# Will this change to a Trainium2 kernel pass its check?

The kernel runs 3 model parts in a row (pythia1b, helium, granmoe) on the 8 cores of one Trainium2 chip. It is written with Tile and Bass and kept as a source tree under src/, which a build step joins into one file. The check builds it, runs it in the instruction-level simulator with the race detector on, and compares the outputs with a reference. The source before the change passes.

## The change

~~~diff
--- a/src/common/exchange.py
+++ b/src/common/exchange.py
@@ -12,6 +12,11 @@
         self.slot += 1
         inc = self.cc.remote_dma_broadcast_einops(dst, src, remote_sem=sem, **pattern)
         self.cc.wait_inc(sem, inc, acquire=[dst])
+    def probe(self, dst, src):
+        sem = self.cc.sems[self.slot]
+        self.slot += 1
+        inc = self.cc.remote_dma_broadcast_einops(dst, src, remote_sem=sem, repeat="R p t -> S p R t")
+        self.cc.wait_inc(sem, inc, acquire=[dst], block_collective=True)
     def scatter_parts(self, dst, src):
         self.send(dst, src, rearrange="R p S t -> S p R t")
     def gather_tiles(self, dst, src):
--- a/src/schedule.py
+++ b/src/schedule.py
@@ -2,6 +2,7 @@
 from src.common.exchange import Exchange
 from src.common.kernel import Kernel
 from src.common.order import Section, wait
+from src.common.names import BF
 from src.granmoe import keys, load as granmoe_load, mix as granmoe_mix, norm as granmoe_norm, output, project as granmoe_project
 from src.granmoe import rotation, scores as granmoe_scores
 from src.granmoe.plan import Plan as GranmoePlan
@@ -18,7 +19,8 @@
     targets = [*k.py.recv[LATE], *k.py.recv[EARLY], *k.py.y, k.he.last_recv, k.gr.recv, k.he.all_rows, k.py.all_rows[EARLY]]
     drams = [k.he.recv_dram[:, :, :, :], k.py.all_rows[LATE][:, :, :]]
     with tc.manual_schedule():
-        k.x = Exchange(k, [t[:] for t in targets] + drams, 14)
+        k.pd = [k.nc.dram_tensor(f"probe{i}", [128, 8, 2], BF) for i in range(3)]
+        k.x = Exchange(k, [t[:] for t in targets] + drams + [t[:, :, :] for t in k.pd], 15)
         first_rows(k)
         attention_and_late_rows(k)
         late_exchange(k)
@@ -30,6 +32,7 @@
 def first_rows(k):
     weights = load.weights(k)
     setup.early(k)
+    k.x.probe(k.pd[0][:, :, :], k.ones[:, 0:2])
     with Section(k) as s:
         load.rows(k, s)
         k.stream.batch(s, k.small[0], k.vectors[0].loads(), k.nc.scalar)
@@ -39,6 +42,7 @@
     load.residual(k)
     project.emit(k)
     rotation.emit(k)
+    k.x.probe(k.pd[1][:, :, :], k.py.v[:, 0, 0:2])
 def attention_and_late_rows(k):
     p = k.py
     with Section(k) as s:
~~~

## Review

The diff adds Exchange.probe, a list k.pd of three DRAM tensors, a larger semaphore count of 15, and two probe calls in src/schedule.py. This look reads the hunk's first file, src/common/exchange.py: how are the semaphores allotted by slot, how does send wait, and what does the constructor do with the list of targets and the number 14?

~~~text
$ cat -n src/common/exchange.py | sed -n '1,60p'
1	ALL = [list(range(8))]
2	class Exchange:
3	    def __init__(self, k, targets, slots):
4	        self.k = k
5	        self.guard = k.tc.collective(replica_groups=ALL, shared_outs=targets, sems=slots)
6	        self.cc = self.guard.__enter__()
7	        self.slot = 0
8	    def close(self):
9	        self.guard.__exit__(None, None, None)
10	    def send(self, dst, src, **pattern):
11	        sem = self.cc.sems[self.slot]
12	        self.slot += 1
13	        inc = self.cc.remote_dma_broadcast_einops(dst, src, remote_sem=sem, **pattern)
14	        self.cc.wait_inc(sem, inc, acquire=[dst])
15	    def scatter_parts(self, dst, src):
16	        self.send(dst, src, rearrange="R p S t -> S p R t")
17	    def gather_tiles(self, dst, src):
18	        self.send(dst, src, repeat="R p t -> S p R t")
19	    def gather_rows(self, dst, src):
20	        self.send(dst, src, repeat="R p t f -> S p t (R f)")
~~~

Semaphores are taken as cc.sems[self.slot] with slot rising by one per send, and the constructor passes slots to tc.collective as sems and the targets as shared_outs. The diff has two probe calls yet raises slots by one, 14 to 15, and allots three DRAM tensors. This look, at the second file of the diff, asks: how many sends follow in src/schedule.py, and in which order do the stages run?

~~~text
$ cat -n src/schedule.py | sed -n '1,80p'
1	from src.common import rows, setup
2	from src.common.exchange import Exchange
3	from src.common.kernel import Kernel
4	from src.common.order import Section, wait
5	from src.granmoe import keys, load as granmoe_load, mix as granmoe_mix, norm as granmoe_norm, output, project as granmoe_project
6	from src.granmoe import rotation, scores as granmoe_scores
7	from src.granmoe.plan import Plan as GranmoePlan
8	from src.helium import down as helium_down, fold as helium_fold, gate, load as helium_load, norm as helium_norm
9	from src.helium.plan import Plan as HeliumPlan
10	from src.pythia1b import down, fold, load, mix, norm, project, scores, tables, up
11	from src.pythia1b.config import EARLY, LATE
12	from src.pythia1b.plan import Plan as PythiaPlan
13	EVEN, ODD = range(0, 16, 2), range(1, 16, 2)
14	def run(tc, ins, outs):
15	    k = Kernel(tc, ins, outs)
16	    setup.place(k)
17	    k.py, k.he, k.gr = PythiaPlan(k), HeliumPlan(k), GranmoePlan(k)
18	    targets = [*k.py.recv[LATE], *k.py.recv[EARLY], *k.py.y, k.he.last_recv, k.gr.recv, k.he.all_rows, k.py.all_rows[EARLY]]
19	    drams = [k.he.recv_dram[:, :, :, :], k.py.all_rows[LATE][:, :, :]]
20	    with tc.manual_schedule():
21	        k.x = Exchange(k, [t[:] for t in targets] + drams, 14)
22	        first_rows(k)
23	        attention_and_late_rows(k)
24	        late_exchange(k)
25	        helium(k)
26	        granmoe(k)
27	        ends(k)
28	        k.x.close()
29	    k.arena.close()
30	def first_rows(k):
31	    weights = load.weights(k)
32	    setup.early(k)
33	    with Section(k) as s:
34	        load.rows(k, s)
35	        k.stream.batch(s, k.small[0], k.vectors[0].loads(), k.nc.scalar)
36	        k.stream.batch(s, k.small[1], k.vectors[1].loads() + load.angles(k) + granmoe_load.angles(k), k.nc.sync)
37	        k.stream.run(s, weights)
38	        norm.emit(k, s)
39	    load.residual(k)
40	    project.emit(k)
41	    rotation.emit(k)
42	def attention_and_late_rows(k):
43	    p = k.py
44	    with Section(k) as s:
45	        k.stream.run(s, helium_load.gate_up(k, 0))
46	        scores.emit(k, s)
47	        up.tiles(k, s, LATE, (0, 1))
48	        mix.turn(k, s, LATE)
49	        up.tiles(k, s, LATE, (2,))
50	        mix.values(k, s, LATE)
51	        up.tiles(k, s, LATE, (3,))
52	        mix.turn(k, s, EARLY)
53	        up.tiles(k, s, LATE, (4,))
54	        mix.values(k, s, EARLY)
55	        up.tiles(k, s, LATE, (5, 6, 7))
56	        s.frees(k.mark["scores"], p.q, p.k)
57	    with Section(k) as s:
58	        tables.residual(k, s)
59	    for j, which in enumerate((EVEN, ODD)):
60	        with Section(k) as s:
61	            down.tiles(k, s, LATE, which)
62	        k.x.scatter_parts(p.recv[LATE][j][:], p.part[LATE][j][:])
63	def late_exchange(k):
64	    p = k.py
65	    with Section(k) as s:
66	        up.tiles(k, s, EARLY, (0, 1, 2))
67	        fold.tile(k, s, LATE, 0)
68	    k.x.gather_tiles(p.y[0][:], p.own[LATE][0][:])
69	    with Section(k) as s:
70	        fold.tile(k, s, LATE, 1)
71	    k.x.gather_tiles(p.y[1][:], p.own[LATE][1][:])
72	    with Section(k) as s:
73	        up.tiles(k, s, EARLY, (3, 4, 5, 6, 7))
74	        rows.turn(k, s, p.own[LATE], p.rows[LATE])
75	def helium(k):
76	    with Section(k) as s:
77	        gains = helium_norm.gains(k, s)
78	        wait(k.nc.sync, gains[8])
79	        k.stream.run(s, helium_load.gate_up(k, 1))
80	        gate.emit(k, s, gains, helium_norm.squares(k, s), range(4))
~~~

Lines 62, 68 and 71 of src/schedule.py hold sends before line 80, and the close is at line 28; the total was not shown there. This look, from the slot counter in src/common/exchange.py, asks for every use of k.x, of k.ones, and of the tile p.v that the second probe reads, together with where their setup stands.

~~~text
$ grep -rnE 'k\.x\b|\.ones\b|(py|p)\.v\b|self\.v\b|\.slot\b|scatter_parts|gather_(tiles|rows)|block_collective' src
src/schedule.py:21:        k.x = Exchange(k, [t[:] for t in targets] + drams, 14)
src/schedule.py:28:        k.x.close()
src/schedule.py:62:        k.x.scatter_parts(p.recv[LATE][j][:], p.part[LATE][j][:])
src/schedule.py:68:    k.x.gather_tiles(p.y[0][:], p.own[LATE][0][:])
src/schedule.py:71:    k.x.gather_tiles(p.y[1][:], p.own[LATE][1][:])
src/schedule.py:91:    k.x.send(k.he.last_recv[:], k.he.last[:], repeat="R p d t -> S p R d t")
src/schedule.py:95:    k.x.send(k.he.recv_dram[:, :, :, :], k.he.part[:], rearrange="R p (S a) t -> S p R a t")
src/schedule.py:98:    k.x.gather_rows(p.all_rows[LATE][:, :, :], p.rows[LATE][:])
src/schedule.py:101:    k.x.scatter_parts(p.recv[EARLY][0][:], p.part[EARLY][0][:])
src/schedule.py:116:    k.x.scatter_parts(p.recv[EARLY][1][:], p.part[EARLY][1][:])
src/schedule.py:123:    k.x.send(k.gr.recv[:], k.gr.part[:], repeat="R p n -> S p R n")
src/schedule.py:126:    k.x.gather_rows(k.he.all_rows[:], k.he.rows[:])
src/schedule.py:135:    k.x.gather_rows(p.all_rows[EARLY][:], p.rows[EARLY][:])
src/common/setup.py:7:    k.ones = place("const", 256, "ones", [P, P], BF, (0, 10))
src/common/setup.py:18:    nc.vector.memset(k.ones[:], 1.0)
src/common/rms.py:7:        inst = nc.tensor.matmul(out, lhsT=k.use(k.ones)[:], rhs=sq, start=first and i == 0, stop=last and i == len(squares) - 1)
src/common/exchange.py:7:        self.slot = 0
src/common/exchange.py:11:        sem = self.cc.sems[self.slot]
src/common/exchange.py:12:        self.slot += 1
src/common/exchange.py:15:    def scatter_parts(self, dst, src):
src/common/exchange.py:17:    def gather_tiles(self, dst, src):
src/common/exchange.py:19:    def gather_rows(self, dst, src):
src/pythia1b/mix.py:27:        pairs = [(p.v[0:n, j, m * P:(m + 1) * P], p.pt[half][0:n, j, :]) for j, n in key_tiles(half)]
src/pythia1b/mix.py:32:    s.frees(done, p.v, p.pt[half])
src/pythia1b/project.py:31:    return done, evacuate.copy(k, nc.scalar, bank, done, p.v[:, i, :], bank.f[:, 0:256])
src/pythia1b/project.py:63:        s.frees(there, p.v)
src/pythia1b/plan.py:27:        self.v = a("att", 8448, "v", [P, 3, 256], BF, (2, 4))
src/granmoe/mix.py:22:            v = p.v[j][0:n, 2 * i:2 * i + 2, :].rearrange("p b e -> p (b e)")
src/granmoe/mix.py:31:    s.frees(done, p.pt, *p.v)
src/granmoe/project.py:29:    new = k.stream.load(s, p.v[2], p.v[2][64:65, :, :], p.vn[:])
src/granmoe/plan.py:14:        self.v = [a("att", 5376 + 3072 * j, f"g_v{j}", [P, 24, 64], BF, (5, 9)) for j in range(3)]
~~~

The grep lists eleven send sites at lines 62, 68, 71, 91, 95, 98, 101, 116, 123, 126 and 135 of src/schedule.py, with line 62 in a loop of two; k.ones is memset at line 18 of setup.py on nc.vector and p.v is written at line 31 of pythia1b/project.py and freed at line 63. This look reads the rest of src/schedule.py: are any of the later sends in loops, and what follows the last one?

~~~text
$ cat -n src/schedule.py | sed -n '81,140p'
81	    with Section(k) as s:
82	        gate.emit(k, s, None, None, range(4, 7))
83	        keys.pad(k, s)
84	        k.stream.run(s, helium_load.down(k))
85	        k.stream.run(s, granmoe_load.cache(k, "k"))
86	        k.stream.run(s, granmoe_load.projections(k))
87	        k.stream.run(s, granmoe_load.cache(k, "v"))
88	        k.stream.run(s, granmoe_load.output(k))
89	    with Section(k) as s:
90	        helium_down.tiles(k, s, range(8))
91	    k.x.send(k.he.last_recv[:], k.he.last[:], repeat="R p d t -> S p R d t")
92	    with Section(k) as s:
93	        helium_down.tiles(k, s, range(8, 16))
94	        output.zeros(k, s)
95	    k.x.send(k.he.recv_dram[:, :, :, :], k.he.part[:], rearrange="R p (S a) t -> S p R a t")
96	def granmoe(k):
97	    p = k.py
98	    k.x.gather_rows(p.all_rows[LATE][:, :, :], p.rows[LATE][:])
99	    with Section(k) as s:
100	        down.tiles(k, s, EARLY, EVEN)
101	    k.x.scatter_parts(p.recv[EARLY][0][:], p.part[EARLY][0][:])
102	    with Section(k) as s:
103	        mark = k.stream.load(s, k.he.recv, k.he.recv[:], k.he.recv_dram[:, :, :, :])
104	        s.frees(mark, k.he.recv_dram)
105	        keys.pairs(k, s, range(12))
106	        down.tiles(k, s, EARLY, ODD[:3])
107	        h, squared = granmoe_norm.rows(k, s)
108	        down.tiles(k, s, EARLY, ODD[3:4])
109	        root = granmoe_norm.root(k, s, squared)
110	        there = granmoe_project.emit(k, s, h, root)
111	        down.tiles(k, s, EARLY, ODD[4:5])
112	        new = granmoe_project.turn(k, s, there)
113	        down.tiles(k, s, EARLY, ODD[5:6])
114	        there = granmoe_scores.emit(k, s)
115	        down.tiles(k, s, EARLY, ODD[6:8])
116	    k.x.scatter_parts(p.recv[EARLY][1][:], p.part[EARLY][1][:])
117	    with Section(k) as s:
118	        there = granmoe_mix.turn(k, s, there)
119	        marks = [helium_fold.tile(k, s, 0)]
120	        there = granmoe_mix.values(k, s, there, new)
121	        marks.append(helium_fold.tile(k, s, 1))
122	        output.project(k, s, there)
123	    k.x.send(k.gr.recv[:], k.gr.part[:], repeat="R p n -> S p R n")
124	    with Section(k) as s:
125	        rows.turn(k, s, k.he.own, k.he.rows, *marks)
126	    k.x.gather_rows(k.he.all_rows[:], k.he.rows[:])
127	    rows.store(k, k.nc.sync, p.all_rows[LATE], k.outs[0], 192)
128	def ends(k):
129	    p = k.py
130	    with Section(k) as s:
131	        fold.tile(k, s, EARLY, 0)
132	    with Section(k) as s:
133	        there = fold.tile(k, s, EARLY, 1)
134	        rows.turn(k, s, p.own[EARLY], p.rows[EARLY], there)
135	    k.x.gather_rows(p.all_rows[EARLY][:], p.rows[EARLY][:])
136	    with Section(k) as s:
137	        output.finish(k, s)
138	    k.nc.scalar.dma_start(out=k.outs[2][:, :], in_=k.gr.rows[:])
139	    rows.store(k, k.nc.sync, k.he.all_rows, k.outs[1], 0)
140	    rows.store(k, k.nc.sync, p.all_rows[EARLY], k.outs[0], 0)
~~~

The grep pointed to p.v at lines 31 and 63 of src/pythia1b/project.py, which the second probe reads right after project.emit and rotation.emit. This look asks: which engine and order write p.v, and what is s.frees at line 63 told to wait on?

~~~text
$ cat -n src/pythia1b/project.py | sed -n '1,66p'
1	from src.common import evacuate, matmul
2	from src.common.names import ACT, ALU, P
3	from src.common.order import Section, wait
4	from src.pythia1b import rotary, tables
5	from src.pythia1b.config import K, ROWS, SCALE
6	def affine(k, out, gain, bias, c, engine=None):
7	    nc, p = k.nc, k.py
8	    if engine is nc.scalar:
9	        return k.act.up(engine.activation(out=out[:, c, :], in_=p.xt[:, c, :], func=ACT.Identity, bias=k.col(bias, c), scale=k.col(gain, c)))
10	    return k.dve.up(nc.vector.tensor_scalar(out=out[:, c, :], in0=p.xt[:, c, :], scalar1=k.col(gain, c), scalar2=k.col(bias, c), op0=ALU.mult, op1=ALU.add))
11	def side(k, s, name, m, marks=None):
12	    nc, p = k.nc, k.py
13	    w, out = (p.w_k, p.k) if name == "k" else (p.w_q, p.q)
14	    bank = k.banks.next(s)
15	    wait(nc.tensor, bank.free)
16	    for c in range(K):
17	        wait(nc.tensor, marks and marks[c])
18	        inst = nc.tensor.matmul(bank.f[:, 0:ROWS], lhsT=w[:, c, m * P:(m + 1) * P], rhs=p.ha[:, c, :], start=c == 0, stop=c == K - 1)
19	    done = k.pe.up(inst)
20	    column = k.col("pythia1b_b_" + name, m)
21	    if name == "k":
22	        evacuate.add_column(k, nc.scalar, bank, done, out[:, m, :], bank.f[:, 0:ROWS], column)
23	    else:
24	        evacuate.add_then_scale(k, bank, done, out[:, m, :], bank.f[:, 0:ROWS], column, SCALE)
25	    return done, bank.free
26	def values(k, s, i):
27	    nc, p = k.nc, k.py
28	    bank = k.banks.next(s)
29	    pairs = [(p.ha[:, c, i * P:(i + 1) * P], p.w_v[:, c, :]) for c in range(K)]
30	    done = matmul.group(k, bank, bank.f[:, 0:256], pairs)
31	    return done, evacuate.copy(k, nc.scalar, bank, done, p.v[:, i, :], bank.f[:, 0:256])
32	def emit(k):
33	    p = k.py
34	    with Section(k) as s:
35	        there = k.vectors[0].turn(s)
36	        wait(k.nc.vector, there)
37	        wait(k.nc.scalar, there)
38	        ready = [affine(k, p.ha, "pythia1b_g_a", "pythia1b_b_a", c, k.nc.scalar if c % 3 == 2 else k.nc.vector) for c in range(K)]
39	        there = k.vectors[1].turn(s)
40	        wait(k.nc.vector, there)
41	        wait(k.nc.scalar, there)
42	        for c in range(K):
43	            hm = affine(k, p.hm, "pythia1b_g_m", "pythia1b_b_m", c)
44	        _, k0 = side(k, s, "k", 0, ready)
45	        done_k, k1 = side(k, s, "k", 1)
46	        wait(k.nc.vector, tables.angles(k, s))
47	        _, q0 = side(k, s, "q", 0)
48	        turned_k = rotary.turn(k, s, p.k, k0)
49	        done_q, q1 = side(k, s, "q", 1)
50	        values(k, s, 0)
51	        turned_q = rotary.turn(k, s, p.q, q0)
52	        values(k, s, 1)
53	        done, there = values(k, s, 2)
54	        s.frees(hm, p.xt, p.hm)
55	        s.frees(ready[14], p.xt)
56	        s.frees(done, p.ha, p.w_v)
57	        s.frees(done_k, p.w_k)
58	        s.frees(done_q, p.w_q)
59	        s.frees(k1, p.k)
60	        s.frees(turned_k, p.k)
61	        s.frees(turned_q, p.q, p.cos, p.sin, p.turn)
62	        s.frees(q1, p.q)
63	        s.frees(there, p.v)
64	        s.frees(done, k.swap)
~~~

Lines 62 to 135 of src/schedule.py hold twelve sends, of which only the site at 62 loops, so two probes make fourteen of fifteen slots and the index cannot overrun. In project.py, values evacuates p.v on nc.scalar and line 63 hands only the third mark to s.frees. Opened hazards: probe reads of k.ones and p.v before their writes, a blocked queue, and unwritten DRAM. What do Section and frees in src/common/order.py wait on or release?

~~~text
$ cat -n src/common/order.py | sed -n '1,60p'
1	class Count:
2	    def __init__(self, tc, name):
3	        self.name, self.sem = name, tc.alloc_semaphore(name)
4	        self.n = 0
5	        self.entry = 0
6	        self.seen = {}
7	    def up(self, inst, after=None, by=1):
8	        if after is not None and after[1] > after[0].entry:
9	            inst.wait_op(after[0].sem, after[1] - after[0].entry, "sem-ge")
10	        inst.then_inc(self.sem, by)
11	        self.n += by
12	        return self, self.n
13	def wait(engine, *marks):
14	    for mark in marks:
15	        if mark is None:
16	            continue
17	        count, value = mark
18	        if value > count.entry and value > count.seen.get(engine, 0):
19	            engine.wait_ge(count.sem, value - count.entry)
20	            count.seen[engine] = value
21	class Section:
22	    def __init__(self, k):
23	        self.k, self.done, self.last, self.constants = k, {}, {}, {}
24	    def __enter__(self):
25	        for count in self.k.counts:
26	            count.entry = count.n
27	            count.seen = {}
28	        self.guard = self.k.tc.tile_critical(done=self.done)
29	        self.guard.__enter__()
30	        self.banks = {}
31	        self.k.section = self
32	        return self
33	    def frees(self, mark, *tensors):
34	        count, value = mark
35	        assert value > count.entry, "a mark from before this section"
36	        for t in tensors:
37	            before = self.last.get((t.name, count.name))
38	            self.last[t.name, count.name] = (count, max(value, before[1] if before else 0), t)
39	    def __exit__(self, *exc):
40	        if exc[0] is None:
41	            for bank in self.banks.values():
42	                if bank.free is not None and bank.free[1] > bank.free[0].entry:
43	                    self.frees(bank.free, bank.tensor)
44	            for count, value, t in self.last.values():
45	                self.done.setdefault((count.sem, value - count.entry), []).append(t[:])
46	            for count in self.k.counts:
47	                if count.n > count.entry:
48	                    self.done.setdefault((count.sem, count.n - count.entry), [])
49	            if self.done:
50	                self.done[next(iter(self.done))].extend(t[:] for t in self.constants.values())
51	            self.k.section = None
52	        return self.guard.__exit__(*exc)
~~~

order.py shows that Section passes frees as a done map to tc.tile_critical, one semaphore value per tile and count, and that a wait on an older mark is skipped at or below count.entry. The p.v mark of line 63 in project.py therefore travels to later Tile-ordered readers, if Tile honours done. This look, from the ones hit at setup.py 7 and 18, asks: which order covers the memset of k.ones, and what do setup.place and early run first?

~~~text
$ cat -n src/common/setup.py | sed -n '1,50p'
1	from src.common import constants
2	from src.common.names import ACT, BF, F32, P
3	from src.common.vectors import FIRST, SECOND, Vectors
4	def place(k):
5	    place = k.arena.place
6	    k.ident = place("const", 0, "ident", [P, P], BF, (0, 10))
7	    k.ones = place("const", 256, "ones", [P, P], BF, (0, 10))
8	    k.mask = place("const", 512, "mask", [96, 192], BF, (0, 3))
9	    k.swap = place("const", 896, "swap", [64, 64], BF, (0, 2))
10	    k.eps = place("const", 2272, "eps", [P, 2], F32, (0, 10))
11	    k.vectors = [Vectors(k, 1024, FIRST, "a"), Vectors(k, 2304, SECOND, "b")]
12	def early(k):
13	    nc = k.nc
14	    nc.scalar.preload_act_table(ACT.Sqrt)
15	    constants.identity(nc, k.ident[:])
16	    nc.vector.memset(k.eps[:, 0:1], 1e-6)
17	    nc.vector.memset(k.eps[:, 1:2], 1e-5)
18	    nc.vector.memset(k.ones[:], 1.0)
19	    constants.swap_matrix(nc, k.swap[:], 32)
20	    constants.causal_mask(nc, k.mask[:], 96)
21	def column(k, name, i):
22	    v = k.vectors[0] if name in k.vectors[0].first else k.vectors[1]
23	    at = v.first[name] + i
24	    return k.use(v.cols)[:, at:at + 1]
25	def columns(k, name, n):
26	    v = k.vectors[0] if name in k.vectors[0].first else k.vectors[1]
27	    return k.use(v.cols)[:, v.first[name]:v.first[name] + n]
~~~

setup.early runs the memset of k.ones outside a Section, ahead of the first probe, so its order rests on Tile's own tracking. The open points are what wait_inc does with block_collective, how remote_dma_broadcast_einops orders its source, and whether unused shared_outs or unused semaphores are refused at exit. Where in lib/ are these names defined, and which lines carry checks on them?

~~~text
$ grep -rnE 'block_collective|def (remote_dma_broadcast_einops|wait_inc|collective)\b|shared_outs' lib/concourse
(library or docs, not printed)
~~~

The grep pointed to lib/concourse/tile.py, lines 607 to 806 for the collective's rules and wait_inc, and 952 for the start of the broadcast, plus line 656 of lib/concourse/open_sends.py, whose message names block_collective in one of two accepted waits. This look, at tile.py lines 735 to 814, asks: what must a collective's user do per slot, and which waits does Pool execute?

~~~text
$ cat -n lib/concourse/tile.py | sed -n '735,814p'
(library or docs, not printed)
~~~

tile.py, lines 735 to 806, showed that block_collective makes the marker an executed Pool wait that holds this collective's later sends, and deadlocks if a peer needs one of them before sending what is counted; buffers in acquire are guarded for later accesses. SBUF write blocks are mentioned there. This look, at the broadcast at bass.py line 811 which the earlier grep named, asks: what sizes, alignments and destinations does it accept?

~~~text
$ cat -n lib/concourse/bass.py | sed -n '811,890p'
(library or docs, not printed)
~~~

Lines 811 to 846 of bass.py show only a wrapper that hands all arguments to the Rust part, so sizes, alignments and destinations stay open. The earlier grep also pointed to open_sends.py line 656, whose message accepts block_collective waits or a gpsimd wait in a critical section. This look asks: what limit on sends left open does that file enforce, and would two probes with executed waits consume or release it?

~~~text
$ cat -n lib/concourse/open_sends.py | sed -n '600,668p'
(library or docs, not printed)
~~~

open_sends.py, lines 600 to 661, showed that its refusal concerns descriptor-ring resets under sends counted on a local_sem; Exchange.probe passes none, as the diff shows, so the limit does not reach it. Left open are source ordering, 4-byte neighbouring writes into DRAM, and later rewriting of p.v's bytes. At tile.py line 952, named by the earlier grep: what does Tile order for a send's source and destination?

~~~text
$ cat -n lib/concourse/tile.py | sed -n '952,1031p'
(library or docs, not printed)
~~~

tile.py lines 952 to 1009 showed the declared-destination check, an entry-barrier wait and the shared issue-order token; they did not show how the Rust part orders the source or treats 4-byte DRAM writes. Those two points and the later reuse of the bytes of p.v stay open. The question now is whether the check on the changed kernel agrees with a weighing of them as likely harmless.

## Verdict

1. The change adds two broadcasts into new DRAM tensors, each followed by a wait that Pool executes (tile.py 746). No printed line outside the diff names k.pd; pd[2] is declared without a send.
2. Slots: the grep over src/ lists eleven send sites; line 62 of schedule.py loops twice, giving twelve sends. Two probes make fourteen, below fifteen. Whether the unused slot and target are accepted was not read; likely they are.
3. Deadlock: a probe issues its send before its wait (the diff), and the wait holds later sends, signals and waits of the collective (tile.py 747). The first send needs k.ones and the second p.v, both made locally ahead of it; no line read shows a peer needing a later send. A deadlock is unlikely.
4. Sources: setup.py 18 fills k.ones before the first probe. project.py 31 copies p.v on nc.scalar, and line 63 hands the third copy's mark to s.frees; order.py 44-45 exports it in done. Tile likely makes the send wait; evacuate.copy and the Rust part were not read.
5. Later reuse of p.v: its bytes start at 8448 (pythia1b/plan.py 27), where g_v1 starts at 5376 + 3072 (granmoe/plan.py 14). The send's guard on its source was not read; open, likely ordered.
6. The greatest risk is neighbouring 4-byte writes from eight cores into DRAM. tile.py 741 speaks of SBUF write blocks; DRAM handling is open. Likely result: passes, with added waiting.

Forecast: passes.

## The check

~~~text
tile_stack_pythia1b_helium_granmoe.py: 48 modules, 1296 lines
Relative error of output 0 in the simulator: 4.121e-03
Relative error of output 1 in the simulator: 4.894e-03
Relative error of output 2 in the simulator: 5.015e-03
1 passed
~~~

## What the pass rests on

The check passed with output errors between 4.121e-03 and 5.015e-03, so the verdict agrees, while the reason stays unread. The second probe's read of p.v rests on line 63 of src/pythia1b/project.py, which puts p.v into the done map. This look, from tc.tile_critical in order.py line 28, asks: where is it defined, and where does lib/ handle tensors that done leaves out?

~~~text
$ grep -rnE 'def tile_critical|not in .*done|done: |``done``|done=' lib/concourse/tile.py
(nothing)
~~~

The pattern matched no line of tile.py, so the question of omitted tensors is not answered. This look widens the search from tc.tile_critical of order.py line 28 to the whole of lib/concourse: which file defines or describes it, and what lines speak of tensors accessed in the block but missing from done?

~~~text
$ grep -rnE 'def tile_critical|``done``|`done=|done: ' lib/concourse
(library or docs, not printed)
~~~

The grep pointed to lib/concourse/tile_rust.pyi line 849 as the definition of tile_critical, with done at line 854, and to line 418 of lib/concourse/tile_autobufs_cs.py, which says boundary instructions name what a body uses and done omits. This look reads the stub from line 849: what happens at the end of a critical block to tensors that done leaves out?

~~~text
$ cat -n lib/concourse/tile_rust.pyi | sed -n '845,915p'
(library or docs, not printed)
~~~

The stub at tile_rust.pyi lines 849 to 855 carries no text on tensors that done leaves out, so the question stays open; tile_autobufs_cs.py line 418 suggests boundary instructions then cover them, so omitting p.v would likely stay safe. A mark that comes too early would likely not. What do the docs say of done in a critical block, for named and for omitted tensors?

~~~text
$ grep -rnE 'done=|`done`|done\b.*(critical|semaphore)|critical.*\bdone\b' docs
(library or docs, not printed)
~~~

02-tile.md, hit at lines 118 to 160, says a tile listed in done counts as finished when its values are reached, and that the drains stay if done omits a tensor written by the context or one placed by alloc_sbuf_tensor_at; so an early value for p.v is the telling change, not omission. Line 31 of project.py points to evacuate.copy. Which counter does it raise for p.v, and is bank.free of the k sides on that same counter?

~~~text
$ cat -n src/common/evacuate.py | sed -n '1,40p'
1	from src.common.names import ACT, ALU
2	from src.common.order import wait
3	def copy(k, engine, bank, ready, out, in_):
4	    wait(engine, ready)
5	    if engine is k.nc.scalar:
6	        bank.free = k.act.up(engine.copy(out=out, in_=in_))
7	    else:
8	        bank.free = k.dve.up(engine.tensor_copy(out=out, in_=in_))
9	    return bank.free
10	def add_column(k, engine, bank, ready, out, in_, column):
11	    wait(engine, ready)
12	    if engine is k.nc.scalar:
13	        bank.free = k.act.up(engine.activation(out=out, in_=in_, func=ACT.Identity, bias=column, scale=1.0))
14	    else:
15	        bank.free = k.dve.up(engine.tensor_scalar_add(out, in_, column))
16	    return bank.free
17	def add_tensor(k, bank, ready, out, in_, other, column=None):
18	    nc = k.nc
19	    wait(nc.vector, ready)
20	    if column is None:
21	        inst = nc.vector.tensor_tensor(out=out, in0=in_, in1=other, op=ALU.add)
22	    else:
23	        inst = nc.vector.scalar_tensor_tensor(out=out, in0=in_, scalar=column, in1=other, op0=ALU.add, op1=ALU.add)
24	    bank.free = k.dve.up(inst)
25	    return bank.free
26	def add_then_scale(k, bank, ready, out, in_, column, factor):
27	    wait(k.nc.vector, ready)
28	    bank.free = k.dve.up(k.nc.vector.tensor_scalar(out=out, in0=in_, scalar1=column, scalar2=factor, op0=ALU.add, op1=ALU.mult))
29	    return bank.free
~~~

evacuate.py lines 6 and 13 show that copy and add_column on nc.scalar both raise k.act, so k1 of project.py line 45 lies on the counter of p.v's mark, three copies earlier. The try replaces p.v's mark at line 63 by k1: does the check fault the read of p.v, and with which message?

Line 63 of src/pythia1b/project.py frees p.v at the k.act value of the third copy, and order.py 44-45 hands that value to tile_critical's done, where 02-tile.md says it marks a listed tile finished. It holds the second probe's send until nc.scalar has copied v. With k1, the k.act value of the second k evacuation, p.v counts as finished before values writes any of it, so the send may read it too early.

~~~diff
--- a/src/pythia1b/project.py
+++ b/src/pythia1b/project.py
@@ -60,6 +60,6 @@
         s.frees(turned_k, p.k)
         s.frees(turned_q, p.q, p.cos, p.sin, p.turn)
         s.frees(q1, p.q)
-        s.frees(there, p.v)
+        s.frees(k1, p.v)
         s.frees(done, k.swap)
 
~~~

Data race: the race detector likely raises RaceCondition between an nc.scalar copy into p.v and the read of p.v[:, 0, 0:2] by the second probe's send; an uninitialized read there is the second possibility.

~~~text
tile_stack_pythia1b_helium_granmoe.py: 48 modules, 1296 lines
E   concourse.bass_interp.WorkerRaceCondition: Worker process crashed during simulation: 2 (exit code 1), 3 (exit code 1), 4 (exit code 1), 5 (exit code 1), 6 (exit code 1), 7 (exit code 1), 8 (exit code 1)
E   Worker 2 raised bass_rust.RaceCondition: Single-core race (core 1)
E   READ(timed_kernel/v_133) without proper synchronization with prior op WRITE(timed_kernel/v_133) which is Activation instruction #23, but this READ is only synchronized with Activation instructions through #22.
E   Prior Instruction I-660 : ACT TensorCopy wait:S[pe]>=19 out=[dt.bfloat16@timed_kernel/v_133_set:[[768, 128], [1, 256]]] in=[dt.float32@bank2_set:[[512, 128], [1, 256]]]  update:S[act]++1 layer=timed_kernel
E   Current Instruction I-771 :  PL RemoteDMABroadcastHostgenTriggerAnt wait:S[act]>=15 out=[dt.bfloat16@probe1_set:[[1, 1], [1, 2048]]] in=[dt.bfloat16@timed_kernel/v_133_set:[[768, 128], [1, 2]]] contiguous_bytes=4 remote_sem=119 remote_sem_name=collective_1_88 local_sem_update=SyncUpdate(sync_type='semaphore', id=145, ant_name='DMAHOSTGEN2_88', update_mode='sem-add-imm', update_value=16, update_reg=None) src_stride_d=0 src_stride_i=262144 src_stride_j=0 dst_stride_s=4 dst_stride_i=32 dst_stride_j=0 dim_i=128 dim_j=1 dst_shared=False cce=0 cce_dtype=0 replica_group_size=8 port_peer_only=False  layer=timed_kernel
E   Prior WRITE AP: PhysicalAccessPattern(ap=[[768, 128], [1, 256]], offset=0, dtype=dt.bfloat16, dynamic_ap_info=None, memref='timed_kernel/v_133', memsetref='timed_kernel/v_133_set', shape_register=None, bass_ap=None)
E   Current READ AP: PhysicalAccessPattern(ap=[[768, 128], [1, 2]], offset=0, dtype=dt.bfloat16, dynamic_ap_info=None, memref='timed_kernel/v_133', memsetref='timed_kernel/v_133_set', shape_register=None, bass_ap=None)
E   Shadow view of prior WRITE:464
E   Shadow view of current READ:601
E   Prior Instruction Traceback:
E     File "test_sim_stack_pythia1b_helium_granmoe.py", line 1161, in test_tile_stack_pythia1b_helium_granmoe
E       _rtest()
E     File "test_sim_stack_pythia1b_helium_granmoe.py", line 867, in test_tile_stack_pythia1b_helium_granmoe
E       _ret = tile_stack_pythia1b_helium_granmoe_kernel(tc, ins, outs)
E     File "src/main.py:15, in tile_stack_pythia1b_helium_granmoe_kernel
E       schedule__run(tc, ins, outs)
E     File "src/schedule.py:24, in schedule__run
E       schedule__first_rows(k)
E     File "src/schedule.py:43, in schedule__first_rows
E       pythia1b_project__emit(k)
E     File "src/pythia1b/project.py:50, in pythia1b_project__emit
E       pythia1b_project__values(k, s, 0)
E     File "src/pythia1b/project.py:31, in pythia1b_project__values
E       return done, common_evacuate__copy(k, nc.scalar, bank, done, p.v[:, i, :], bank.f[:, 0:256])
E     File "src/common/evacuate.py:6, in common_evacuate__copy
E       bank.free = k.act.up(engine.copy(out=out, in_=in_))
E   Current Instruction Traceback:
E     File "test_sim_stack_pythia1b_helium_granmoe.py", line 1161, in test_tile_stack_pythia1b_helium_granmoe
E       _rtest()
E     File "test_sim_stack_pythia1b_helium_granmoe.py", line 867, in test_tile_stack_pythia1b_helium_granmoe
E       _ret = tile_stack_pythia1b_helium_granmoe_kernel(tc, ins, outs)
E     File "src/main.py:15, in tile_stack_pythia1b_helium_granmoe_kernel
E       schedule__run(tc, ins, outs)
E     File "src/schedule.py:24, in schedule__run
E       schedule__first_rows(k)
E     File "src/schedule.py:45, in schedule__first_rows
E       k.x.probe(k.pd[1][:, :, :], k.py.v[:, 0, 0:2])
E     File "src/common/exchange.py:18, in probe
E       inc = self.cc.remote_dma_broadcast_einops(dst, src, remote_sem=sem, repeat="R p t -> S p R t")
E     File "concourse/tile.py", line 989, in remote_dma_broadcast_einops
...
E     File "concourse/bass.py", line 830, in remote_dma_broadcast_einops
E   caused by RuntimeError: in instruction I-771: OpDebugInfo(OpDebugInfoData { op_name: None, tensorizer_id: None, filename: Some("tile_stack_pythia1b_helium_granmoe.py"), lineno: Some(21), bass_funcname: Some("common_exchange__Exchange.probe"), kernel_name: Some("test_tile_stack_pythia1b_helium_granmoe:timed_kernel"), 
E   (The other workers' errors are in this exception's `raised`, and on stderr.)
1 failed
~~~

## Why

The second probe's send reads p.v[:, 0, 0:2], which nc.scalar fills in src/pythia1b/project.py line 31. Line 63 frees p.v at the mark of the third copy, and src/common/order.py lines 44-45 put that mark, a value of semaphore act, into done. With k1 in its place, the send waited for act>=15, and the detector raised RaceCondition between the first copy into p.v and the send's read; with the original mark the changed kernel passed. The runs do not isolate the order behind the first probe's read of k.ones, the 4-byte DRAM writes, the waits with block_collective, or the later reuse of p.v's bytes. In these runs, p.v's done mark held when it came from the last of nc.scalar's three copies into p.v, and failed when it came from an evacuation ahead of them.

Read before the verdict: src/common/exchange.py:1-60, src/schedule.py:1-80, src/schedule.py:81-140, src/pythia1b/project.py:1-66, src/common/order.py:1-60, src/common/setup.py:1-50, lib/concourse/tile.py:735-814, lib/concourse/bass.py:811-890, lib/concourse/open_sends.py:600-668, lib/concourse/tile.py:952-1031.
